# Will this change to a Trainium2 kernel pass its check?

The kernel runs 3 model parts in a row (gemma, jetmoe, whisper) on the 8 cores of one Trainium2 chip. It is written with Tile and Bass and kept as a source tree under src/, which a build step joins into one file. The check builds it, runs it in the instruction-level simulator with the race detector on, and compares the outputs with a reference. The source before the change passes.

## The change

~~~diff
--- a/src/common/ring.py
+++ b/src/common/ring.py
@@ -5,6 +5,7 @@
     first: int
     sources: list
     window: int = None
+    parts: int = 1
     def listed(self):
         return self.ring.holding(self.first, self.first + len(self.sources))
     def load(self, sync):
@@ -12,26 +13,38 @@
         for i, (src, shape) in enumerate(self.sources, self.first):
             if i >= ring.count:
                 sync.wait_ge(ring.freed, i - ring.count + 1)
-            if self.window and i >= self.window:
-                ring.take(sync, i - self.window)
             size = 1
             for extent in shape:
                 size *= extent
             dst = ring.slots[i % ring.count][:, 0:size]
             if len(shape) == 2:
                 dst = dst.rearrange("p (a d) -> p a d", a=shape[0])
-            sync.dma_start(out=dst, in_=src).then_inc(ring.fed[i % ring.count], 16)
+            step = dst.shape[1] // self.parts
+            for at in range(0, dst.shape[1], step):
+                if self.window and len(ring.dues) >= self.window:
+                    sync.wait_ge(*ring.dues[-self.window])
+                sem = ring.due(i)
+                sync.dma_start(out=dst[:, at : at + step], in_=src[:, at : at + step]).then_inc(sem, 16)
 class Ring:
     def __init__(self, sems, count):
         self.count, self.slots = count, []
         self.fed = sems.many("fed", count)
         self.freed = sems.one("freed")
+        self.counts = [0] * count
+        self.dues = []
+        self.complete = {}
     def holding(self, first, end):
         return [self.slots[i % self.count] for i in range(first, min(end, first + self.count))]
-    def feed(self, first, sources, window=None):
-        return Feed(self, first, sources, window)
+    def feed(self, first, sources, window=None, parts=1):
+        return Feed(self, first, sources, window, parts)
+    def due(self, i):
+        n = i % self.count
+        self.counts[n] += 16
+        self.complete[i] = self.fed[n], self.counts[n]
+        self.dues.append(self.complete[i])
+        return self.fed[n]
     def take(self, engine, i):
-        engine.wait_ge(self.fed[i % self.count], 16 * (i // self.count + 1))
+        engine.wait_ge(*self.complete[i])
         return self.slots[i % self.count]
 class Signals:
     def __init__(self):
--- a/src/jetmoe/config.py
+++ b/src/jetmoe/config.py
@@ -27,7 +27,7 @@
 N_PIECES = ND * F // PIECE
 BLOCKS_PER_PIECE = PIECE // P
 RING = 11
-EARLY = 5
+EARLY = 7
 BLOCKS_BEFORE = 11
 GROUPS = ((0, 6), (6, 4), (10, 3), (13, 3))
 N_GROUPS = len(GROUPS)
--- a/src/jetmoe/loads.py
+++ b/src/jetmoe/loads.py
@@ -14,8 +14,8 @@
     k.stream.aside(
         k.nc.scalar, [(k.gates_own[b::TB, :], k.ins["gates"][bass.ds(first + P * b, QOWN), :]) for b in range(TB)]
     )
-def load_ring(k, first, end, after=None, window=None):
-    k.stream.section(f"ring{first}", [k.ring.feed(first, k.pieces[first:end], window)], after=after)
+def load_ring(k, first, end, **how):
+    k.stream.section(f"ring{first}", [k.ring.feed(first, k.pieces[first:end], **how)])
 def keep_own_rows(k):
     for _, rank in k.net.topology.arms(POOL):
         for b in range(TB):
--- a/src/jetmoe/order.py
+++ b/src/jetmoe/order.py
@@ -102,6 +102,7 @@
     k.arrivals.append(send_rows(k, LAST))
     for i in range(LAST):
         collect(k, i)
+def last_sums(k):
     sum_batch(k, LAST)
     collect(k, LAST)
 def end(k):
--- a/src/schedule.py
+++ b/src/schedule.py
@@ -1,6 +1,6 @@
 from src.common.handover import in_place, to_everyone
 from src.common.order import Warm, look_back
-from src.gemma.config import NG, NT
+from src.gemma.config import NT
 from src.gemma.order_attention import attention_half
 from src.gemma.down import output_columns, store as store_gemma
 from src.gemma.plan import place_output
@@ -9,8 +9,8 @@
 from src.jetmoe.config import D as D_JETMOE, EARLY, LAST, OWN, RING, TB, batch_columns
 from src.jetmoe.loads import load_gates, load_ring, weight_pieces
 from src.jetmoe.order import (
-    begin_start, end, fall_back, first_part, fourth_part, gather, last_rows, last_tiles, load_counts, projections, rows,
-    second_part, shared_tile, third_part, turn_half,
+    begin_start, end, fall_back, first_part, fourth_part, gather, last_rows, last_sums, last_tiles, load_counts,
+    projections, rows, second_part, shared_tile, third_part, turn_half,
 )
 from src.jetmoe.plan import add_slots, place_gates, place_last_bank, place_ring
 from src.whisper.config import D as D_WHISPER
@@ -19,29 +19,30 @@
     background, before_x, cross_half, first_norm, first_residual, mlp_half as whisper_mlp, queries, self_attention,
 )
 from src.whisper.plan import open_exchange, place_first, place_late, place_middle, place_small, place_x
-def early_pieces(j, end):
+def early_pieces(j, end, window=1):
     first = len(j.ring.slots)
     add_slots(j, end)
-    load_ring(j, first, end, window=2)
+    load_ring(j, first, end, window=window, parts=4)
 def gemma(g, j):
     attention_half(g)
     place_gates(j)
     load_gates(j)
     first_units(g)
     other_units(g, 1)
+    j.pieces = weight_pieces(j.ins)
+    place_ring(j)
+    early_pieces(j, 2)
     other_units(g, 2)
 def gemma_to_jetmoe(g, j):
     place_output(g)
     j.x = in_place(g.out_all, D_JETMOE)
-    j.pieces = weight_pieces(j.ins)
-    place_ring(j)
-    look_back(g.nc, [g.hid[NT - 1, NG - 1]])
     early_pieces(j, 3)
     down_tile(g, 0)
     first_part(j)
-    early_pieces(j, EARLY)
+    early_pieces(j, 5, window=8)
     down_tile(g, 1)
     second_part(j)
+    early_pieces(j, EARLY)
     down_tile(g, 2)
     third_part(j)
     down_tile(g, 3, lambda: fourth_part(j))
@@ -94,13 +95,15 @@
     last_rows(j)
     place_middle(w)
     background(w)
-    end(j)
 def whisper(j, w):
+    def expert_layer_end():
+        last_sums(j)
+        end(j)
+        place_late(w)
     open_exchange(w)
     place_small(w)
-    place_late(w)
     first_norm(w)
-    self_attention(w)
+    self_attention(w, expert_layer_end)
     first_residual(w)
     store(j, 0)
     queries(w)
--- a/src/whisper/order.py
+++ b/src/whisper/order.py
@@ -40,7 +40,7 @@
     evacuate_qk(k)
     swap_c(k)
     project_qkv(k, 2)
-def self_attention(k):
+def self_attention(k, meanwhile):
     run = k.bg.run
     self_transposes(k)
     run("T00 T01")
@@ -55,6 +55,7 @@
     k.warm(1, 0)
     self_mix_o(k)
     gather_mix_o(k)
+    meanwhile()
     run("K00b")
     self_transposes_c(k)
     run("T10")
~~~

## Review

The change splits ring feeds into parts, moves ring pieces earlier, and moves the last sums of the expert layer into self_attention. It reorders calls in src/schedule.py around gemma, gemma_to_jetmoe and whisper. The question is what the order of calls is there before the change.

~~~text
$ cat -n src/schedule.py | sed -n '1,80p'
1	from src.common.handover import in_place, to_everyone
2	from src.common.order import Warm, look_back
3	from src.gemma.config import NG, NT
4	from src.gemma.order_attention import attention_half
5	from src.gemma.down import output_columns, store as store_gemma
6	from src.gemma.plan import place_output
7	from src.gemma.order_mlp import down_tile, end as end_gemma, first_units, last_share, other_units
8	from src.jetmoe.combine import store, sum_batch
9	from src.jetmoe.config import D as D_JETMOE, EARLY, LAST, OWN, RING, TB, batch_columns
10	from src.jetmoe.loads import load_gates, load_ring, weight_pieces
11	from src.jetmoe.order import (
12	    begin_start, end, fall_back, first_part, fourth_part, gather, last_rows, last_tiles, load_counts, projections, rows,
13	    second_part, shared_tile, third_part, turn_half,
14	)
15	from src.jetmoe.plan import add_slots, place_gates, place_last_bank, place_ring
16	from src.whisper.config import D as D_WHISPER
17	from src.whisper.loads import load_first
18	from src.whisper.order import (
19	    background, before_x, cross_half, first_norm, first_residual, mlp_half as whisper_mlp, queries, self_attention,
20	)
21	from src.whisper.plan import open_exchange, place_first, place_late, place_middle, place_small, place_x
22	def early_pieces(j, end):
23	    first = len(j.ring.slots)
24	    add_slots(j, end)
25	    load_ring(j, first, end, window=2)
26	def gemma(g, j):
27	    attention_half(g)
28	    place_gates(j)
29	    load_gates(j)
30	    first_units(g)
31	    other_units(g, 1)
32	    other_units(g, 2)
33	def gemma_to_jetmoe(g, j):
34	    place_output(g)
35	    j.x = in_place(g.out_all, D_JETMOE)
36	    j.pieces = weight_pieces(j.ins)
37	    place_ring(j)
38	    look_back(g.nc, [g.hid[NT - 1, NG - 1]])
39	    early_pieces(j, 3)
40	    down_tile(g, 0)
41	    first_part(j)
42	    early_pieces(j, EARLY)
43	    down_tile(g, 1)
44	    second_part(j)
45	    down_tile(g, 2)
46	    third_part(j)
47	    down_tile(g, 3, lambda: fourth_part(j))
48	    begin_start(j)
49	    turn_half(j, 0, 0)
50	    last_share(g)
51	    gather(j, 0)
52	    output_columns(g, 2)
53	    turn_half(j, 0, 1)
54	    gather(j, 1)
55	    turn_half(j, 1, 0)
56	    output_columns(g, 3)
57	    place_last_bank(j)
58	    turn_half(j, 1, 1)
59	    shared_tile(j, 0)
60	    gather(j, 2)
61	    turn_half(j, 2, 0)
62	    shared_tile(j, 1)
63	    turn_half(j, 2, 1)
64	    load_counts(j)
65	    end_gemma(g)
66	def jetmoe(g, j, w):
67	    store_gemma(g, range(NT - 1))
68	    look_back(g.nc, [g.out_all[NT - 1]])
69	    add_slots(j, RING)
70	    load_ring(j, EARLY, RING)
71	    store_gemma(g, [NT - 1])
72	    last_tiles(j)
73	    g.map.free("rows")
74	    j.map.free("hidden")
75	    fall_back(j)
76	    j.map.free("keep", "temp")
77	    load_ring(j, RING, None)
78	    place_x(w)
79	    projections(j, w.x_landing)
80	def jetmoe_to_whisper(j, w):
~~~

The change moves place_ring, place_late and add_slots to other moments. The question is what src/jetmoe/plan.py gives the ring slots, the gates and the last bank.

~~~text
$ cat -n src/jetmoe/plan.py | sed -n '1,80p'
1	from src.common.arena import Space
2	from src.common.ring import Ring
3	from src.common.types import F32, I32, N_CORES, P
4	from src.jetmoe.config import (
5	    BATCHES, CAP, D, DSL, E, FSJ, FSL, IN_SBUF, ND, NF, N_BANKS, OWN, PIECE, RING, T, TB, batch_width,
6	)
7	def place_gates(k):
8	    k.gates = k.map.tile("gates", "gates", [P, TB, E])
9	    k.gT16 = k.map.tile("gates", "gT16", [P, ND])
10	def place_early(k):
11	    m: Space = k.map
12	    k.ws = m.tile("shared", "ws", [P, 2, ND, FSL])
13	    k.wsd = m.tile("shared", "wsd", [P, FSJ, DSL])
14	    k.gates_own = m.tile("early", "gates_own", [OWN, E])
15	    k.lower = m.tile("early", "lower", [P, P])
16	    k.iota1 = m.tile("early", "iota1", [P, CAP], F32)
17	    k.before = m.tile("early", "before", [P, E + 1])
18	    k.pair = m.tile("early", "pair", [P, OWN])
19	    k.is_mine = m.tile("early", "is_mine", [P, E], F32)
20	    k.total = m.tile("early", "total", [P, E])
21	    k.gT = m.tile("early", "gT", [P, ND], F32)
22	    k.pos1 = m.tile("early", "pos1", [P, TB, E], F32)
23	    k.pick = m.tile("early", "pick", [P, TB, CAP])
24	    k.starts = m.tile("early", "starts", [1, E + 1], I32)
25	    k.weigh = m.tile("early", "weigh", [P, 2, OWN])
26	    k.groups = m.tile("early", "groups", [P, N_CORES + 1])
27	    k.limit = m.tile("early", "limit", [N_CORES + 1, 1], F32)
28	    k.flag = m.tile("early", "flag", [1, 1], I32)
29	    k.ssq = m.tile("early", "ssq", [P, TB], F32)
30	    k.rstd = m.tile("early", "rstd", [P, TB], F32)
31	def place_ring(k):
32	    k.ring = Ring(k.sems, RING)
33	def add_slots(k, end):
34	    for n in range(len(k.ring.slots), end):
35	        k.ring.slots.append(k.map.tile(f"slot{n}", f"slot{n}", [P, PIECE]))
36	def place_start(k):
37	    m = k.map
38	    k.xT = m.tile("xT", "xT", [P, ND, T])
39	    k.sx = m.tile("rows", "sx", [P, D])
40	    k.hT = m.tile("rows", "hT", [P, ND, CAP])
41	    k.hsT = m.tile("rows", "hsT", [P, 2, T])
42	    k.s_send = m.tile("rows", "s_send", [P, TB, DSL])
43	    k.slot_rstd = m.tile("rows", "slot_rstd", [P, CAP], F32)
44	    k.hs_last = m.tile("rows", "hs_last", [P, FSL])
45	    k.sg_last = m.tile("rows", "sg_last", [P, FSL], F32)
46	    k.bank = [None, *(m.bank("all", [P, 512], turn=i) for i in range(1, N_BANKS))]
47	def place_last_bank(k):
48	    k.bank[0] = k.map.bank("all", [P, 512])
49	def place_experts(k):
50	    m = k.map
51	    k.hs_all = m.tile("hs_all", "hs_all", [P, FSJ, T])
52	    k.y_recv = [m.tile("arrive", f"y_recv{i}", [P, 2, batch_width(i)]) for i in range(len(BATCHES))]
53	    k.near, k.far = [], []
54	    for i, in_sbuf in enumerate(IN_SBUF):
55	        n, rows = batch_width(i), T - in_sbuf * OWN
56	        k.near.append(m.tile("near", f"near{i}", [P, in_sbuf // 2, n]))
57	        k.far.append([k.nc.dram_tensor(f"far{i}", [rows, n], k.near[i].dtype)] if rows else [])
58	    k.sg = m.tile("sg", "sg", [P, NF, CAP], F32)
59	def place_routed(k):
60	    k.map.free("xT")
61	    k.hid = k.map.tile("routed", "hid", [P, NF, CAP])
62	    k.yw = k.map.tile("routed", "yw", [P, ND, 2, N_CORES, 16])
63	def place_send(k):
64	    k.map.free("shared")
65	    k.y_send = [k.map.tile("send", f"y_send{i}", [P, 2, batch_width(i)]) for i in range(len(BATCHES))]
66	def open_exchange(k, *hand_over):
67	    landing = [k.hs_all, k.sx[0:OWN, :], *k.y_recv, *k.near, *(far for fars in k.far for far in fars), *hand_over]
68	    k.ex = k.net.open(landing, sends=3 + 2 * len(BATCHES) + len(hand_over) * 2, lanes=7)
~~~

plan.py lines 33-35 give each slot its own region named slot{n}. The moved end(j) now follows open_exchange(w), place_small, and gather_mix_o. The question is what src/whisper/order.py reads in first_norm and self_attention up to the line after gather_mix_o.

~~~text
$ cat -n src/whisper/order.py | sed -n '1,80p'
1	from src.common.order import Background, look_back
2	from src.common.spread import feature_columns
3	from src.common.types import P
4	from src.whisper.columns import co_projection, o_projection, residual
5	from src.whisper.config import NK
6	from src.whisper.cross_attn import (
7	    cross_mix, cross_norm, cross_out, cross_q, cross_q_tiles, cross_qc_tile, cross_scores, cross_softmax,
8	    cross_spread, cross_transpose, fold_cq, spread_cq, swap_cq,
9	)
10	from src.whisper.cross_kv import kv_units, reads, swap_k, swap_v
11	from src.whisper.layer_norm import ln1_normalize, ln1_transpose
12	from src.whisper.loads import late_loads, load_second, middle_loads
13	from src.whisper.mlp import (
14	    down, exchange_partials, final_residual, fold_up, gather_output, mlp, reduce_columns, store,
15	)
16	from src.whisper.prologue import clear_middle_head, constants, core_registers, qkv_bias, residual_columns, row_tables
17	from src.whisper.self_attn import (
18	    evacuate_qk, evacuate_v, gather_mix_c, gather_mix_o, project_qkv, self_mix_c, self_mix_o, self_mix_transpose,
19	    self_scores, self_softmax, self_transposes, self_transposes_c, swap_c,
20	)
21	def before_x(k):
22	    k.nc.scalar.preload_act_table_set("natural_log_exp_and_others")
23	    constants(k)
24	    core_registers(k)
25	    feature_columns(k, k.rowsA, k.lnA, k.map.bank("ln_rows", [P, NK, 2]))()
26	    qkv_bias(k)
27	def background(k):
28	    k.bg = Background(k, kv_units(k), reads)
29	    k.late = late_loads(k)
30	    k.middle = middle_loads(k)
31	def first_norm(k):
32	    load_second(k, ln1_normalize(k))
33	    k.warm(5, 4)
34	    ln1_transpose(k)
35	    k.warm(4, 4)
36	    out = residual_columns(k)
37	    project_qkv(k, 0)
38	    project_qkv(k, 1)
39	    out()
40	    evacuate_qk(k)
41	    swap_c(k)
42	    project_qkv(k, 2)
43	def self_attention(k):
44	    run = k.bg.run
45	    self_transposes(k)
46	    run("T00 T01")
47	    self_scores(k, 0)
48	    self_scores(k, 1)
49	    evacuate_v(k)
50	    run("k_bias K00a K01a")
51	    k.warm(2, 0)
52	    self_softmax(k, 0)
53	    self_softmax(k, 1)
54	    self_mix_transpose(k, (0, 1))
55	    k.warm(1, 0)
56	    self_mix_o(k)
57	    gather_mix_o(k)
58	    run("K00b")
59	    self_transposes_c(k)
60	    run("T10")
61	    self_scores(k, 2)
62	    run("T11")
63	    self_softmax(k, 2)
64	    run("K01b T20")
65	    self_mix_transpose(k, (2,))
66	    k.warm(1, 4)
67	    self_mix_c(k)
68	    gather_mix_c(k)
69	    row_tables(k)
70	    clear_middle_head(k)
71	    run("K10 K11 T21")
72	    k.stream.behind(k.middle[0], k.last)
73	def first_residual(k):
74	    run = k.bg.run
75	    run("M0 own K20")
76	    k.res1 = residual(k, "residual", k.xb, 4, 0, "res1")
77	    o_projection(k, lambda: run("K21 T30"), lambda: run("T31"))
78	def queries(k):
79	    bg = k.bg
80	    bg.run("norms K30")
~~~

src/whisper/order.py lines 31-57 run swap_c, gather_mix_o and residual_columns before the moved end of the expert layer. An overlap between the slots of the expert and whisper exchanges would decide. The question is how many BATCHES, RING, EARLY, and LAST the source fixes, plus the uses of net.open.

~~~text
$ grep -rnE '^(BATCHES|LAST|EARLY|RING|IN_SBUF|PIECE|N_PIECES|ND|FSJ|CAP|T|D)\b|\bEARLY\b|net\.open\(|sum_to_owners|def _batches|N_BATCHES' src
src/jetmoe/config.py:4:T = 512
src/jetmoe/config.py:6:D = 2048
src/jetmoe/config.py:7:ND = D // P
src/jetmoe/config.py:14:FSJ = FSL // 16
src/jetmoe/config.py:19:CAP = 168
src/jetmoe/config.py:26:PIECE = 2 * UNIT
src/jetmoe/config.py:27:N_PIECES = ND * F // PIECE
src/jetmoe/config.py:29:RING = 11
src/jetmoe/config.py:30:EARLY = 5
src/jetmoe/config.py:36:BATCHES = ((0,), (1,), (2, 3))
src/jetmoe/config.py:37:LAST = 2
src/jetmoe/config.py:38:IN_SBUF = (2, 4, 8)
src/jetmoe/overflow.py:86:    k.net.sum_to_owners(part[:, :], mine[:, :])
src/jetmoe/plan.py:68:    k.ex = k.net.open(landing, sends=3 + 2 * len(BATCHES) + len(hand_over) * 2, lanes=7)
src/whisper/config.py:2:T = 96
src/whisper/config.py:3:D = 1280
src/whisper/plan.py:105:    k.ex = k.net.open(landing, sends=19, lanes=1, ledger=True)
src/schedule.py:9:from src.jetmoe.config import D as D_JETMOE, EARLY, LAST, OWN, RING, TB, batch_columns
src/schedule.py:42:    early_pieces(j, EARLY)
src/schedule.py:70:    load_ring(j, EARLY, RING)
src/gemma/order_mlp.py:37:    k.ex_hid = k.net.open(k.hid.values(), sends=12, lanes=5)
src/gemma/config.py:2:T = 512
src/gemma/config.py:4:D = 2304
src/gemma/config.py:13:CAP = 50.0
src/gemma/plan.py:64:    k.ex = k.net.open(landing, sends=24, lanes=6)
src/gemma/plan.py:75:    k.ex_out = k.net.open([k.rows["z"], *k.out_all], sends=8, lanes=8)
src/common/exchange.py:5:RING = 42
src/common/exchange.py:30:    def sum_to_owners(self, parts, mine):
~~~

exchange.py RING is 42, and the expert exchange takes 3+6+2+7=18 slots while the whisper one takes 19+1=20, together 38. The question now is what send_rows and the sums in src/jetmoe/combine.py use: banks and tiles.

~~~text
$ grep -rnE . src/jetmoe/combine.py
1:from src.common.exchange import dealt
2:from src.common.handover import store_on_root
3:from src.common.matmul import copy, product, turn_out
4:from src.common.types import ACT, ALU, BF16, DVE, F32, P, SP, ts
5:from src.jetmoe.config import BATCHES, CAP, E, GROUPS, IN_SBUF, OWN, QOWN, SUM_BANKS, TB, WIN, batch_columns, in_batch
6:def owned_mask(k):
7:    k.mask_own = k.map.tile("route", "mask_own", [OWN, E], BF16)
8:    k.nc.vector.tensor_scalar(k.mask_own[:], k.gates_own[:], 0.0, None, ALU.not_equal)
9:def owned_products(k):
10:    for i, (lhsT, rhs) in enumerate(((k.own_before[:], k.total[:]), (k.lower[0:OWN, 0:OWN], k.mask_own[:]))):
11:        product(k.nc, k.route_ps[0:OWN, 32 + i * E : 32 + (i + 1) * E], lhsT, rhs)
12:def owned_positions(k):
13:    k.own_pos = k.map.tile("route", "own_pos", [OWN, 2, E], F32)
14:    copy(k.nc, DVE, k.own_pos[:].rearrange("m a e -> m (a e)"), k.route_ps[0:OWN, 32 : 32 + 2 * E])
15:def weigh_rows(k):
16:    nc, tile = k.nc, k.map.tile
17:    ext, loc, r1, weight = (tile("route", name, [OWN, E], F32) for name in ("ext", "loc", "r1", "weight"))
18:    nc.vector.tensor_scalar(ext[:], k.own_pos[:, 0, :], float(CAP - WIN), 0.0, ALU.subtract, ALU.max)
19:    nc.vector.tensor_tensor(loc[:], k.own_pos[:, 1, :], ext[:], ALU.add)
20:    nc.vector.scalar_tensor_tensor(r1[:], loc[:], 1.0, k.mask_own[:], ALU.add, ALU.mult)
21:    copy(nc, DVE, weight[:], k.gates_own[:])
22:    k.q = tile("route", "q", [OWN, 2, E, 16], BF16)
23:    index = k.iota1[0:OWN, 0:WIN].rearrange("p (u r) -> p u r", u=2)
24:    for e in range(E):
25:        nc.vector.tensor_scalar(
26:            k.q[:, :, e, :], index, r1[:, e : e + 1], weight[:, e : e + 1], ALU.is_equal, ALU.mult
27:        )
28:def weigh_turn(k):
29:    turn_out(k, "weigh", ACT, k.weigh[:], [k.q[:, u].rearrange("p e r -> p (e r)") for u in range(2)])
30:def send_rows(k, i):
31:    return k.ex.everyone(k.y_recv[i][:], k.y_send[i][:], tracked=i == 0, **dealt(2))
32:def sum_places(k, g):
33:    width, (_, at) = GROUPS[g][1] * P // len(SUM_BANKS[g]), in_batch(g)
34:    for n, (name, b) in enumerate(SUM_BANKS[g].items()):
35:        yield slice(at + n * width, at + (n + 1) * width), k.bank[b][0:OWN, 0:width], name
36:def start_sums(k, g):
37:    at = batch_columns(in_batch(g)[0]).start
38:    for cols, ob, _ in sum_places(k, g):
39:        sx = k.sx[:, at + cols.start : at + cols.stop]
40:        k.nc.tensor.matmul(ob, k.pair[:], sx, start=True, stop=False, skip_group_check=True)
(71 lines in all)
~~~

combine.py lines 32-40 put partial sums in k.bank[b] by SUM_BANKS, opened with start=True before the batch is summed. The question is which banks sum_batch(LAST) then reads, and on which engines.

~~~text
$ cat -n src/jetmoe/combine.py | sed -n '41,71p'
41	def finish_sums(k, g):
42	    rows = k.y_recv[in_batch(g)[0]]
43	    for cols, ob, _ in sum_places(k, g):
44	        for u in range(2):
45	            k.nc.tensor.matmul(
46	                ob, k.weigh[:, u, :], rows[:, u, cols], start=False, stop=u == 1, skip_group_check=True
47	            )
48	def copy_sums(k, g):
49	    for cols, ob, name in sum_places(k, g):
50	        copy(k.nc, DVE if name == "vector" else ACT, k.near[in_batch(g)[0]][0:OWN, 0, cols], ob)
51	def sum_batch(k, i):
52	    for g in BATCHES[i]:
53	        start_sums(k, g)
54	    k.arrivals[i].wait()
55	    for g in BATCHES[i]:
56	        finish_sums(k, g)
57	        copy_sums(k, g)
58	def collect(k, i):
59	    near, far = k.near[i], k.far[i]
60	    def place(rank):
61	        if rank < IN_SBUF[i]:
62	            return near[ts(rank % 2, OWN), rank // 2, :]
63	        return far[0][ts(rank - IN_SBUF[i], OWN), :]
64	    landing = [near[:], *(rows[:, :] for rows in far)]
65	    k.ex.root(place, near[0:OWN, 0, :], landing, settle=i == len(BATCHES) - 1)
66	def store(k, i):
67	    cols, n = batch_columns(i), IN_SBUF[i] * QOWN
68	    out = k.out[:, cols].rearrange("(b q) f -> b q f", b=TB)
69	    near = [(out[b, 0:n, :].rearrange("(a q) f -> q a f", q=2 * QOWN), k.near[i][b:P:TB, :, :]) for b in range(TB)]
70	    far = [(out[:, n:P, :], rows[:, :].rearrange("(q b) f -> b q f", b=TB)) for rows in k.far[i]]
71	    store_on_root(k, {SP: near + far})
~~~

SUM_BANKS is imported from src/jetmoe/config.py (combine.py line 5). The question is which banks SUM_BANKS gives the last groups.

~~~text
$ cat -n src/jetmoe/config.py | sed -n '1,80p'
1	from src.common.matmul import Accumulators
2	from src.common.plan import BANKS
3	from src.common.types import EIGHT, N_CORES, P
4	T = 512
5	TB = T // P
6	D = 2048
7	ND = D // P
8	E = 8
9	F = 2816
10	NF = F // P
11	FS = 1408
12	FSL = FS // N_CORES
13	FSA, FSB = P, FSL - P
14	FSJ = FSL // 16
15	DSL = D // N_CORES
16	OWN = T // N_CORES
17	QOWN = OWN // TB
18	EPS = 1e-5
19	CAP = 168
20	WIN = 32
21	STRIDE = 170
22	PER_BANK = 3
23	SUMS = Accumulators(PER_BANK, CAP, STRIDE)
24	N_BANKS = 8
25	UNIT = 2048
26	PIECE = 2 * UNIT
27	N_PIECES = ND * F // PIECE
28	BLOCKS_PER_PIECE = PIECE // P
29	RING = 11
30	EARLY = 5
31	BLOCKS_BEFORE = 11
32	GROUPS = ((0, 6), (6, 4), (10, 3), (13, 3))
33	N_GROUPS = len(GROUPS)
34	DOWN_BANKS = ((0, 3), (3, 3), (6, 2), (8, 2), (10, 3), (13, 3))
35	CUT_BANKS, TURN_BANKS, SUM_BANKS = (BANKS["jetmoe"][name] for name in ("cut", "turned", "sums"))
36	BATCHES = ((0,), (1,), (2, 3))
37	LAST = 2
38	IN_SBUF = (2, 4, 8)
39	DOWN = (
40	    [(r, 2, 0, 16) for r in range(0, 10, 2)]
41	    + [(r, 4, 0, 6) for r in range(10, 22, 4)]
42	    + [(r, 6, 6, 4) for r in range(10, 22, 6)]
43	    + [(r, 4, 10, 6) for r in range(10, 22, 4)]
44	)
45	COMPLETE = (7, 9, 12, 12)
46	SEND_BEHIND = 2 * N_PIECES + COMPLETE[1]
47	def input_shard_spec():
48	    return {
49	        "w_gate": (EIGHT, None, None),
50	        "w_up": (EIGHT, None, None),
51	        "w_down": (EIGHT, None, None),
52	        "w_sg": (None, EIGHT),
53	        "w_su": (None, EIGHT),
54	        "w_sd": (None, EIGHT),
55	    }
56	def batch_columns(i):
57	    first, (last, n) = GROUPS[BATCHES[i][0]][0], GROUPS[BATCHES[i][-1]]
58	    return slice(first * P, (last + n) * P)
59	def batch_width(i):
60	    return batch_columns(i).stop - batch_columns(i).start
61	def in_batch(g):
62	    i = next(i for i, groups in enumerate(BATCHES) if g in groups)
63	    return i, GROUPS[g][0] * P - batch_columns(i).start
~~~

config.py lines 2 and 35 take SUM_BANKS from BANKS in src/common/plan.py, where the whisper banks stand too. The question is which banks whisper uses for the steps up to gather_mix_o, against those of the expert sums.

~~~text
$ cat -n src/common/plan.py | sed -n '80,150p'
80	PLAN = {"all": _ALL, "gemma": _GEMMA, "jetmoe": _JETMOE, "whisper": _WHISPER}
81	BANKS = {
82	    "gemma": {
83	        "xT": (0, 1, 6),
84	        "k": 2,
85	        "v": 3,
86	        "q": (4, 5),
87	        "rot": 7,
88	        "scores": 6,
89	        "pT": 1,
90	        "mix": 7,
91	        "g_a2": 0,
92	        "g_m2": 2,
93	        "y": (2, 3),
94	        "row_y": 1,
95	        "row_x": 7,
96	        "row_z": 0,
97	        "sum_y": 0,
98	        "sum_x": 6,
99	        "sum_z": 0,
100	        "x1T": 0,
101	        "r2": 6,
102	        "w_gate": (4, 2),
103	        "w_up": (5, 3),
104	        "w_gate_section": (0, 2, 4),
105	        "w_up_section": (1, 3, 5),
106	        "y2": (6, 7),
107	    },
108	    "jetmoe": {
109	        "route": 5,
110	        "weigh": 4,
111	        "all": tuple(range(N_BANKS)),
112	        "x_turned": 6,
113	        "shared": 0,
114	        "shared_turned": 6,
115	        "shared_rows": (6, 7),
116	        "gathered": (1, 2, 3, 4, 5, 7),
117	        "cut": ({"vector": 0, "scalar": 1}, {"vector": 2, "scalar": 3}, {"vector": 4}, {"scalar": 5}),
118	        "turned": ((6, 7), (6, 7), (6, 7), (6, 7)),
119	        "sums": ({"vector": 0, "scalar": 1}, {"vector": 2, "scalar": 3}, {"vector": 0}, {"scalar": 1}),
120	    },
121	    "whisper": {
122	        "ln_rows": 5,
123	        "b_qkv": 4,
124	        "hT": (7, 5),
125	        "x_own": 3,
126	        "qk": 6,
127	        "v": 7,
128	        "qkT": 5,
129	        "qkcT": 7,
130	        "self_scores": (6, 5, 7),
131	        "self_pT": 6,
132	        "self_mix": 5,
133	        "memT": (0, 1),
134	        "kv": (2, 3, 4),
135	        "kv_last": (6, 7),
136	        "columns": (5, 6),
137	        "gram": 7,
138	        "cq_rows": 0,
139	        "cq_gb": 5,
140	        "cq": 7,
141	        "cqT": 7,
142	        "cqcT": 5,
143	        "cross_scores": (0, 3),
144	        "cross_pT": (0, 1, 3, 4),
145	        "norm": 0,
146	        "cross_mix": (2, 5),
147	        "upgb": 4,
148	        "x2T": 7,
149	        "up": (0, 1, 2, 3, 4),
150	        "spread3": 6,
~~~

combine.py 32-57 and common/plan.py line 119 put the last batch (groups 2 and 3) in k.bank[0] and k.bank[1], while line 133 gives whisper's memT the same banks 0 and 1. The question is whether units T00 and T01, run before the moved sums, allocate memT banks.

~~~text
$ grep -rnE 'memT|"T|\.bank\(|def (kv_units|reads|transpose|run|settle)|f"T' src/whisper/cross_kv.py
6:def transpose(k, f, half):
8:        pt = k.map.bank("memT", [P, 5, P], BF16, turn=half)
10:        dst = k.memT[:, 5 * half : 5 * half + 5, ts(f, P)]
18:        pairs = [(k.w_ck[half][:, a, cols], k.memT[:, 5 * half + a, ts(f, P)]) for a in range(5)]
40:                    rhs=k.memT[:, a, ts(f + b, P)], start=a == 0, stop=a == NK - 1,
51:        return [(k.memT[:, 5 * half + a, ts(f, P)], k.w_cv[half][:, a, :]) for a in range(5)]
60:def reads(name, pending):
61:    return pending[0] == "T" and name[0] != "T" and pending[1] == name[1]
62:def kv_units(k):
65:        return k.map.bank(k.kv_banks, shape, turn=next(turns))
70:            units[f"T{f}{n}"] = transpose(k, f, n)
~~~

cross_kv.py lines 8 and 70 confirm that T00 and T01 allocate new PSUM tiles on banks 0 and 1 before the moved sums touch the older k.bank[0] and k.bank[1]. The question is how docs describe using a tile after another took its offset.

~~~text
$ grep -rnE 'offset=|overlap|[Rr]elease.*(tile|slot)|after (its|the) (slot|tile)|evict|superseded|stale' docs
(library or docs, not printed)
~~~

The grep pointed to docs/trainium-docs/programming-models/02-tile.md lines 48-56 on tiles placed by offset. The question is what follows when the older tile, such as k.bank[0], is accessed after a newer tile on its bytes was written.

~~~text
$ cat -n docs/trainium-docs/programming-models/02-tile.md | sed -n '40,85p'
(library or docs, not printed)
~~~

02-tile.md line 48 says, of tiles placed with offset=, that the first write to one waits for the last use of those written before it on the same bytes; T00 would so wait for the moved sums. The question is whether src keeps traced order on the tensor engine or lets the scheduler reorder.

~~~text
$ grep -rnE 'manual_schedule|TileContext\(|def look_back|scheduler|issue_order|psum_pool|tile_pool|sbuf_pool|priority|tile_set' src
src/main.py:10:    with tc.sbuf_pool(name="sbuf", bufs=1) as sbuf, tc.psum_pool(name="psum", bufs=1) as psum:
src/main.py:16:        with tc.manual_schedule():
src/common/order.py:17:def look_back(nc, tiles):
~~~

src/main.py line 16 traces under tc.manual_schedule(), which likely keeps the traced order per engine; nothing read spells that out. The shape of the pieces for parts=4 stayed unread. The question is whether the check stops on the wait cycle of banks 0 and 1.

## Verdict

1. The change splits early ring loads into four parts, loads pieces earlier, and moves sum_batch(LAST), collect(LAST), end and place_late behind gather_mix_o.
2. Ring: the parts of pieces 0-2 go one by one. With window=8, pieces 3-4 wait on parts of pieces 1-2, whose counts grow one part at a time; take waits for the complete count. Whether weight_pieces gives shapes divisible by four is unread, so open, likely harmless.
3. Exchanges: the expert block takes 18 slots, the whisper block 20, in a ring of 42; likely no clash.
4. PSUM weighs most. Groups 2 and 3 of LAST sum in k.bank[0] and k.bank[1] (common/plan.py 119, combine.py 32-57). Before, these sums were traced ahead of whisper's T units. Now run("T00 T01") comes first; transpose allocates memT tiles on banks 0 and 1 (cross_kv.py 8, common/plan.py 133).
5. The first write to a tile placed with offset= waits for the last use of those written before it on the same bytes (02-tile.md 48). That use is now the later sums, behind T00 on the tensor engine under manual_schedule (main.py 16). The waits likely form a cycle: deadlock.

Forecast: deadlock.

## The check

~~~text
tile_stack_gemma_jetmoe_whisper_b.py: 50 modules, 3239 lines
E   concourse.bass_interp.DeadlockException: Deadlock detected!
E   Tile whisper_memT_125_8225 (needed by I-8226, InstMatmult from src/common/matmul.py:28) is waiting for a slot of tag 'offset=0 bytes=2048 bufs=1 align_bytes=32' of pool 'psum' (bufs=1); all of that tag's slots are held by jetmoe_all_114_4244.
E   If the tiles on a line above must be live at the same time, raise bufs= for their tag or give some of them another tag.
E   If tiles on the same bytes must be live at the same time, give one of them other bytes, for example with offset= or a larger ring window.
Core 0 deadlocked waiting for tile slot whisper_memT_125_8225 (space=PSUM, bytes=262144, tag=Some("offset=0 bytes=2048 bufs=1 align_bytes=32_psum_98")) in I-8226
(cores stuck: [0]; every core's waits and its program are in check.log)
1 failed
~~~

## Finding the cause

The check stopped at the build: whisper_memT_125_8225 waits for the bank held by jetmoe_all_114_4244, as the bank 0 hazard described. The question is what check.log adds about the instructions behind I-8226.

~~~text
$ grep -rnE 'jetmoe_all_1|whisper_memT|waiting|held by|combine.py|order.py|I-8226|release' check.log
2:Core 0, ins I-8227, InstMatmult from src/common/matmul.py:28 deadlocked waiting for instruction I-8226, InstMatmult from src/common/matmul.py:28 to start in instruction I-8227
3:Core 0, ins I-8228, InstMatmult from src/common/matmul.py:28 deadlocked waiting for instruction I-8227, InstMatmult from src/common/matmul.py:28 to start in instruction I-8228
4:Core 0, ins I-8228, InstMatmult from src/common/matmul.py:28 deadlocked waiting for instruction I-8226, InstMatmult from src/common/matmul.py:28 to start in instruction I-8228
5:Core 0, ins I-8229, InstMatmult from src/common/matmul.py:28 deadlocked waiting for instruction I-8228, InstMatmult from src/common/matmul.py:28 to start in instruction I-8229
6:Core 0, ins I-8229, InstMatmult from src/common/matmul.py:28 deadlocked waiting for instruction I-8227, InstMatmult from src/common/matmul.py:28 to start in instruction I-8229
7:Core 0, ins I-8229, InstMatmult from src/common/matmul.py:28 deadlocked waiting for instruction I-8226, InstMatmult from src/common/matmul.py:28 to start in instruction I-8229
8:Core 0, ins I-8230, InstMatmult from src/common/matmul.py:28 deadlocked waiting for instruction I-8228, InstMatmult from src/common/matmul.py:28 to start in instruction I-8230
9:Core 0, ins I-8230, InstMatmult from src/common/matmul.py:28 deadlocked waiting for instruction I-8229, InstMatmult from src/common/matmul.py:28 to start in instruction I-8230
10:Core 0, ins I-8230, InstMatmult from src/common/matmul.py:28 deadlocked waiting for instruction I-8227, InstMatmult from src/common/matmul.py:28 to start in instruction I-8230
11:Core 0, ins I-8230, InstMatmult from src/common/matmul.py:28 deadlocked waiting for instruction I-8226, InstMatmult from src/common/matmul.py:28 to start in instruction I-8230
12:Core 0, ins I-8232, InstMatmult from src/common/matmul.py:28 deadlocked waiting for instruction I-8230, InstMatmult from src/common/matmul.py:28 to start in instruction I-8232
13:Core 0, ins I-8233, InstMatmult from src/common/matmul.py:28 deadlocked waiting for instruction I-8232, InstMatmult from src/common/matmul.py:28 to start in instruction I-8233
14:Core 0, ins I-8234, InstMatmult from src/common/matmul.py:28 deadlocked waiting for instruction I-8232, InstMatmult from src/common/matmul.py:28 to start in instruction I-8234
15:Core 0, ins I-8234, InstMatmult from src/common/matmul.py:28 deadlocked waiting for instruction I-8233, InstMatmult from src/common/matmul.py:28 to start in instruction I-8234
16:Core 0, ins I-8235, InstMatmult from src/common/matmul.py:28 deadlocked waiting for instruction I-8232, InstMatmult from src/common/matmul.py:28 to start in instruction I-8235
17:Core 0, ins I-8235, InstMatmult from src/common/matmul.py:28 deadlocked waiting for instruction I-8234, InstMatmult from src/common/matmul.py:28 to start in instruction I-8235
[cut]
~~~

check.log shows the tensor engine stopped from I-8226 on, each instruction behind the one before. The question is how cross_kv.py evacuates the memT and kv banks, so that fresh tiles on banks 0 and 1 for the sums would not meet a pending evacuation.

~~~text
$ cat -n src/whisper/cross_kv.py | sed -n '1,80p'
1	from itertools import count
2	from src.common.matmul import accumulate, affine, copy, turn
3	from src.common.types import ACT, ALU, BF16, DVE, P, ts
4	from src.whisper.config import HF, NF, NK
5	from src.whisper.prologue import vector_units
6	def transpose(k, f, half):
7	    def unit():
8	        pt = k.map.bank("memT", [P, 5, P], BF16, turn=half)
9	        k.last = turn(k.nc, k.const.ident, [(pt[:, a, :], k.mem[f][:, 5 * half + a :: NK]) for a in range(5)])
10	        dst = k.memT[:, 5 * half : 5 * half + 5, ts(f, P)]
11	        return lambda: copy(k.nc, (DVE, ACT)[half], dst, pt[:])
12	    return unit
13	def k_heads(k, f, n, bank):
14	    cell = {}
15	    dst, bias = k.kn[:, HF * n + 128 * f : HF * n + 128 * f + 128], k.b_ckf[:, n : n + 1]
16	    cols = slice(192 * n, 192 * n + 128)
17	    def multiply(half):
18	        pairs = [(k.w_ck[half][:, a, cols], k.memT[:, 5 * half + a, ts(f, P)]) for a in range(5)]
19	        k.last = accumulate(k.nc, cell["ps"][:], pairs, first=half == 0, last=half == 1)
20	    def first():
21	        cell["ps"] = bank([P, P])
22	        multiply(0)
23	    def second():
24	        multiply(1)
25	        ps = cell["ps"]
26	        if n == 0:
27	            return lambda: k.nc.vector.tensor_scalar(out=dst, in0=ps[:], scalar1=bias, scalar2=None, op0=ALU.add)
28	        return lambda: affine(k.nc, ACT, dst, ps[:], 1.0, bias)
29	    def whole():
30	        first()
31	        return second()
32	    return first, second, whole
33	def k_middle(k, f, bank):
34	    def unit():
35	        ps = bank([P, P])
36	        for a in range(NK):
37	            for b in range(2):
38	                k.nc.tensor.matmul(
39	                    ps[64 * b : 64 * b + 64, :], lhsT=k.w_ck[a // 5][:, a % 5, 128:192],
40	                    rhs=k.memT[:, a, ts(f + b, P)], start=a == 0, stop=a == NK - 1,
41	                )
42	        def out():
43	            for b in range(2):
44	                half = slice(64 * b, 64 * b + 64)
45	                affine(k.nc, ACT, k.kco[0:64, ts(f + b, P)], ps[half, :], 1.0, k.b_ckf[half, 2:3])
46	        return out
47	    return unit
48	def v_frames(k, f, bank):
49	    cell = {}
50	    def pairs(half):
51	        return [(k.memT[:, 5 * half + a, ts(f, P)], k.w_cv[half][:, a, :]) for a in range(5)]
52	    def first():
53	        cell["ps"] = bank([P, 320])
54	        k.last = accumulate(k.nc, cell["ps"][:], pairs(0), last=False)
55	    def second():
56	        ps = cell["ps"]
57	        k.last = accumulate(k.nc, ps[:], pairs(1), first=False)
58	        return lambda: k.nc.vector.tensor_tensor(out=k.vn[:, f, :], in0=ps[:], in1=k.b_cvb[:], op=ALU.add)
59	    return first, second
60	def reads(name, pending):
61	    return pending[0] == "T" and name[0] != "T" and pending[1] == name[1]
62	def kv_units(k):
63	    k.kv_banks, turns = "kv", count()
64	    def bank(shape):
65	        return k.map.bank(k.kv_banks, shape, turn=next(turns))
66	    units = vector_units(k, bank)
67	    for f in range(NF):
68	        v = v_frames(k, f, bank)
69	        for n in range(2):
70	            units[f"T{f}{n}"] = transpose(k, f, n)
71	            for part, unit in zip(("a", "b", ""), k_heads(k, f, n, bank)):
72	                units[f"K{f}{n}{part}"] = unit
73	            units[f"V{f}{n}"] = v[n]
74	        if f % 2 == 0:
75	            units[f"M{f}"] = k_middle(k, f, bank)
76	    return units
77	def swap_k(k, lo, hi):
78	    at = slice(128 * lo, 128 * hi)
79	    def moves(par):
80	        other = (1 - par) * HF
~~~

The fresh tiles need every use of k.bank in the expert layer to be known. The question is where src reads k.bank[...] or sum_places.

~~~text
$ grep -rnE '\bbank\[|\.bank\b[^(]|sum_places|place_last_bank|SUM_BANKS' src
src/jetmoe/dispatch.py:17:    return k.bank[k.map.banks("x_turned")][:].bitcast(BF16).rearrange("p (j t) -> p j t", j=ND // 2)
src/jetmoe/dispatch.py:30:    return SUMS.one([k.bank[b] for b in k.map.banks("gathered")], j)
src/jetmoe/dispatch.py:45:    out = k.bank[k.map.banks("gathered")[-1]][:, 2 * STRIDE : 2 * STRIDE + CAP]
src/jetmoe/down.py:16:        k, SUMS.one(k.bank[b:], slot), w, k.hid[:, fb, :],
src/jetmoe/down.py:47:    sums = SUMS.of_bank(k.bank[b], n)
src/jetmoe/down.py:62:        tb = k.bank[b][:].bitcast(BF16)
src/jetmoe/down.py:69:    src, dst = k.bank[TURN_BANKS[g][u]][:].bitcast(BF16)[:, 0:width], k.y_send[i][:, u, at : at + width]
src/jetmoe/down.py:102:    tiles = [k.y_send[LAST], k.yw, k.const.ident, *(k.bank[b] for b in {b for g in some for b in TURN_BANKS[g]})]
src/jetmoe/config.py:35:CUT_BANKS, TURN_BANKS, SUM_BANKS = (BANKS["jetmoe"][name] for name in ("cut", "turned", "sums"))
src/jetmoe/overflow.py:47:        sum_rows(k, k.bank[0][:, ts(b, P)], scratch)
src/jetmoe/overflow.py:48:    copy(nc, DVE, wide[:], k.bank[0][:])
src/jetmoe/overflow.py:59:                accumulate(nc, k.bank[n][:], [(w[n][:, j, :], k.xT[:, j, :]) for j in range(ND)])
src/jetmoe/overflow.py:61:            gated(nc, AF.Silu, out, k.bank[0][:], k.bank[1][:], wide[:], (act[:], act[:], up[:]))
src/jetmoe/overflow.py:72:            ps = k.bank[2 + b % 2][:, 0:CHUNK]
src/jetmoe/shared.py:6:    return k.bank[k.map.banks("shared")]
src/jetmoe/shared.py:16:        return nc.scalar.activation(sg[:], bank[:, 0:FSL], AF.Silu, scale=rs)
src/jetmoe/shared.py:18:        out, up = hs[:].rearrange("p (j i) -> p j i", j=FSJ), by_block(bank[:, FSL : 2 * FSL])
src/jetmoe/shared.py:27:    return k.bank[k.map.banks("shared_turned")][:].bitcast(BF16)[:, 0 : 2 * P]
src/jetmoe/shared.py:46:    return k.bank[banks[b % len(banks)]][:, 0:DSL]
src/jetmoe/order.py:27:    k.warm = Warm(k, make_zeros(k, "zeros"), lambda bank: k.bank[bank])
src/jetmoe/plan.py:46:    k.bank = [None, *(m.bank("all", [P, 512], turn=i) for i in range(1, N_BANKS))]
src/jetmoe/plan.py:47:def place_last_bank(k):
src/jetmoe/plan.py:48:    k.bank[0] = k.map.bank("all", [P, 512])
src/jetmoe/routed.py:37:                k, SUMS.one(k.bank, f), w, k.hT[:, j, :],
src/jetmoe/routed.py:60:        src, dst = SUMS.of_bank(k.bank[b], fs.stop - fs.start), k.sg[:, fs, :]
src/jetmoe/routed.py:64:        src, dst, sg = SUMS.of_bank(k.bank[b], fs.stop - fs.start), k.hid[:, fs, :], k.sg[:, fs, :]
src/jetmoe/routed.py:70:    used = [k.hsT, k.hs_last, k.sg_last, k.rstd, k.const.ident, k.sg, k.hT, k.gT, k.slot_rstd, *k.bank]
src/jetmoe/routed.py:82:    done = {(p.started, 1): [k.hid, *k.bank, *slots], (p.upped, N_BANKS): [k.sg, k.hT]}
src/jetmoe/combine.py:5:from src.jetmoe.config import BATCHES, CAP, E, GROUPS, IN_SBUF, OWN, QOWN, SUM_BANKS, TB, WIN, batch_columns, in_batch
src/jetmoe/combine.py:32:def sum_places(k, g):
src/jetmoe/combine.py:33:    width, (_, at) = GROUPS[g][1] * P // len(SUM_BANKS[g]), in_batch(g)
src/jetmoe/combine.py:34:    for n, (name, b) in enumerate(SUM_BANKS[g].items()):
src/jetmoe/combine.py:35:        yield slice(at + n * width, at + (n + 1) * width), k.bank[b][0:OWN, 0:width], name
src/jetmoe/combine.py:38:    for cols, ob, _ in sum_places(k, g):
src/jetmoe/combine.py:43:    for cols, ob, _ in sum_places(k, g):
src/jetmoe/combine.py:49:    for cols, ob, name in sum_places(k, g):
src/schedule.py:15:from src.jetmoe.plan import add_slots, place_gates, place_last_bank, place_ring
src/schedule.py:58:    place_last_bank(j)
src/common/arena.py:51:        bank = bank[turn % len(bank)] if isinstance(bank, tuple) else bank
src/common/spread.py:22:        self.k, self.diag, self.out_tile, self.bank, self.ps = k, diag, out, bank, []
(42 lines in all)
~~~

cross_kv.py lines 7-11 copy memT banks out by DVE and ACT when the next unit settles them; dispatch, down, routed, overflow and shared use k.bank in earlier phases. The question is whether check.log lists instructions from whisper's mlp.py.

~~~text
$ grep -rnE 'from src/(whisper/mlp|jetmoe/combine|common/topology|common/exchange)\.py:[0-9]+ deadlocked waiting for .*(whisper|jetmoe)/(mlp|combine)' check.log
127:Core 0, ins I-8291, InstMatmult from src/jetmoe/combine.py:40 deadlocked waiting for instruction I-8290, InstMatmult from src/jetmoe/combine.py:40 to start in instruction I-8291
130:Core 0, ins I-8293, InstMatmult from src/jetmoe/combine.py:45 deadlocked waiting for instruction I-8291, InstMatmult from src/jetmoe/combine.py:40 to start in instruction I-8293
131:Core 0, ins I-8293, InstMatmult from src/jetmoe/combine.py:45 deadlocked waiting for instruction I-8290, InstMatmult from src/jetmoe/combine.py:40 to start in instruction I-8293
133:Core 0, ins I-8294, InstMatmult from src/jetmoe/combine.py:45 deadlocked waiting for instruction I-8293, InstMatmult from src/jetmoe/combine.py:45 to start in instruction I-8294
137:Core 0, ins I-8296, InstMatmult from src/jetmoe/combine.py:45 deadlocked waiting for instruction I-8291, InstMatmult from src/jetmoe/combine.py:40 to start in instruction I-8296
138:Core 0, ins I-8296, InstMatmult from src/jetmoe/combine.py:45 deadlocked waiting for instruction I-8294, InstMatmult from src/jetmoe/combine.py:45 to start in instruction I-8296
140:Core 0, ins I-8297, InstMatmult from src/jetmoe/combine.py:45 deadlocked waiting for instruction I-8296, InstMatmult from src/jetmoe/combine.py:45 to start in instruction I-8297
4330:Core 0, ins I-10917, InstActivation from src/whisper/mlp.py:27 deadlocked waiting for instruction I-10916, InstTensorTensor from src/whisper/mlp.py:26 to complete in instruction I-10917
4376:Core 0, ins I-10929, InstActivation from src/whisper/mlp.py:27 deadlocked waiting for instruction I-10928, InstTensorTensor from src/whisper/mlp.py:26 to complete in instruction I-10929
4378:Core 0, ins I-10929, InstActivation from src/whisper/mlp.py:27 deadlocked waiting for instruction I-10917, InstActivation from src/whisper/mlp.py:27 to start in instruction I-10929
4387:Core 0, ins I-10932, InstActivation from src/whisper/mlp.py:27 deadlocked waiting for instruction I-10931, InstTensorTensor from src/whisper/mlp.py:26 to complete in instruction I-10932
4388:Core 0, ins I-10932, InstActivation from src/whisper/mlp.py:27 deadlocked waiting for instruction I-10929, InstActivation from src/whisper/mlp.py:27 to start in instruction I-10932
4396:Core 0, ins I-10934, InstTensorTensor from src/whisper/mlp.py:26 deadlocked waiting for instruction I-10928, InstTensorTensor from src/whisper/mlp.py:26 to start in instruction I-10934
4397:Core 0, ins I-10935, InstActivation from src/whisper/mlp.py:27 deadlocked waiting for instruction I-10934, InstTensorTensor from src/whisper/mlp.py:26 to complete in instruction I-10935
4399:Core 0, ins I-10935, InstActivation from src/whisper/mlp.py:27 deadlocked waiting for instruction I-10932, InstActivation from src/whisper/mlp.py:27 to start in instruction I-10935
4407:Core 0, ins I-10938, InstActivation from src/whisper/mlp.py:27 deadlocked waiting for instruction I-10937, InstTensorTensor from src/whisper/mlp.py:26 to complete in instruction I-10938
[cut]
~~~

The log holds combine.py sums at I-8290 and later, behind I-8226, and mlp.py instructions from I-10916 on, so the trace passed far into whisper. The question is whether fresh tiles on banks 0 and 1 for the last sums break the cycle.

The scheduler refuses whisper_memT_125_8225, a tile at offset 0 of the PSUM pool, because jetmoe_all_114_4244 holds that bank. The expert layer's k.bank[0] is the tile from place_last_bank (src/jetmoe/plan.py 48), and its groups 2 and 3 sum in k.bank[0] and k.bank[1]. The change moved sum_batch(LAST) into last_sums, which self_attention reaches through meanwhile(), that is expert_layer_end, after run("T00 T01"). Unit T00 (src/whisper/cross_kv.py 8) takes bank 0 first, so its matmul I-8226 waits for the last use of the old tile. That use lies behind the sums of combine.py 40 (I-8290, I-8291), which stand after I-8226 on the tensor engine: a cycle. Bank 1 has the same cycle through T01. One way out is to let the old tiles end before T00 and to give the late sums new ones.

~~~diff
--- a/src/jetmoe/order.py
+++ b/src/jetmoe/order.py
@@ -11,7 +11,9 @@
 from src.jetmoe.down import down_section, last_rows_section
 from src.jetmoe.loads import keep_own_rows, load_own_gates, load_shared
 from src.jetmoe.overflow import dense, load_flag, overflow_counts, overflow_flag, overflow_limits, overflow_product
-from src.jetmoe.plan import open_exchange, place_early, place_experts, place_routed, place_send, place_start
+from src.jetmoe.plan import (
+    open_exchange, place_early, place_experts, place_routed, place_send, place_start, place_sum_banks,
+)
 from src.jetmoe.route import (
     count_routed, load_slots_in_use, load_window_starts, make_tables, number_slots, owner_totals, pick_mine,
     window_product, window_starts,
@@ -103,6 +105,7 @@
     for i in range(LAST):
         collect(k, i)
 def last_sums(k):
+    place_sum_banks(k)
     sum_batch(k, LAST)
     collect(k, LAST)
 def end(k):
--- a/src/jetmoe/plan.py
+++ b/src/jetmoe/plan.py
@@ -46,6 +46,9 @@
     k.bank = [None, *(m.bank("all", [P, 512], turn=i) for i in range(1, N_BANKS))]
 def place_last_bank(k):
     k.bank[0] = k.map.bank("all", [P, 512])
+def place_sum_banks(k):
+    for i in range(2):
+        k.bank[i] = k.map.bank("all", [P, 512], turn=i)
 def place_experts(k):
     m = k.map
     k.hs_all = m.tile("hs_all", "hs_all", [P, FSJ, T])
~~~

The build likely orders: the old tiles on banks 0 and 1 end with earlier sums, T00 and T01 follow, then the last sums in new tiles, then T10. The check likely passes; what remains open is a race in the overlap of the two exchanges or in the ring windows.

~~~text
tile_stack_gemma_jetmoe_whisper_b.py: 50 modules, 3245 lines
Relative error of output 0 in the simulator: 7.878e-03
Relative error of output 1 in the simulator: 8.921e-03
Relative error of output 2 in the simulator: 1.002e-02
1 passed
~~~

The fix was run again with one part left out at a time (lines of the changed kernel):
- src/jetmoe/order.py:14: needed; without it: E   NameError: name 'place_sum_banks' is not defined
- src/jetmoe/order.py:106: needed; without it: E   concourse.bass_interp.DeadlockException: Deadlock detected!
- src/jetmoe/plan.py:49: needed; without it: 

## Why

The change moved sum_batch(LAST) into last_sums, which self_attention reaches through expert_layer_end after run("T00 T01"). Groups 2 and 3 of that batch sum in k.bank[0] and k.bank[1] (src/common/plan.py line 119), and transpose in src/whisper/cross_kv.py takes memT tiles on the same banks. The build stopped in Tile's scheduler: whisper_memT_125_8225 at offset 0, needed by matmul I-8226, waited for jetmoe_all_114_4244, while the late sums (combine.py line 40, I-8290 and I-8291) were traced after I-8226. With new tiles taken in last_sums the check passed; leaving out that call brought a deadlock back. The message names offset 0; no run isolates bank 1.

In these runs, the build deadlocked when sums traced after T00 still used the older tile on its bank, and held when that tile's last use was traced before T00.

Read before the verdict: src/schedule.py:1-80, src/jetmoe/plan.py:1-80, src/whisper/order.py:1-80, src/jetmoe/combine.py:41-71, src/jetmoe/config.py:1-80, src/common/plan.py:80-150, docs/trainium-docs/programming-models/02-tile.md:40-85.
